# Will this change to a Trainium2 kernel pass its check?

The kernel runs 3 model parts in a row (bertb, ebf, cerebras) on the 8 cores of one Trainium2 chip. It is written with Tile and Bass and kept as a source tree under src/, which a build step joins into one file. The check builds it, runs it in the instruction-level simulator with the race detector on, and compares the outputs with a reference. The source before the change passes.

## The change

~~~diff
--- a/src/cerebras/project.py
+++ b/src/cerebras/project.py
@@ -9,14 +9,13 @@
     for a in range(2):
         pairs = [(w[:, c, 128 * a : 128 * a + 128], k.t["hx"][:, c, :]) for c in range(6)]
         accumulate(k.nc, k.arena.bank(bank + a, 128, T), pairs).then_inc(k.s.pe, 1)
-def emit(k, n):
+def emit(k, n, before):
     nc, s, t = k.nc, k.s, k.t
     bias = cols(t["bqk2"], 0, 4)
     tables.load(k, tables.LOG_EXP)
     k.regs["slot"] = consts.read(k, "bit", mybir.EngineType.PE, 1)
-    warm(k, 6, 10)
-    nc.tensor.wait_ge(s.dve, n.dve)
-    nc.tensor.wait_ge(s.act, n.act)
+    warm(k, 6, 3)
+    nc.tensor.wait_ge(s.dve, before)
     nc.tensor.wait_ge(s.rx["hand"], 16)
     for a in range(2):
         for c in range(6):
@@ -38,12 +37,14 @@
     nc.vector.tensor_scalar(t["kc"][:, 0, :], k.arena.bank(1, 128, T), bias[2], None, ALU.add).then_inc(s.dve, 1)
     nc.scalar.wait_ge(s.pe, n.pe + 2)
     nc.scalar.activation(out=t["kc"][:, 1, :], in_=k.arena.bank(2, 128, T), func=ACT.Identity, bias=bias[3]).then_inc(s.act, 1)
+    nc.tensor.wait_ge(s.dve, before + 12)
     transposed(k, "q", 3)
     nc.vector.wait_ge(s.pe, n.pe + 3)
     nc.vector.tensor_scalar(t["qc"][:, 0, :], k.arena.bank(3, 128, T), bias[0], SCALE, ALU.add, ALU.mult).then_inc(s.dve, 1)
     nc.scalar.wait_ge(s.pe, n.pe + 4)
     nc.scalar.activation(out=t["qc"][:, 1, :], in_=k.arena.bank(4, 128, T), func=ACT.Identity, bias=bias[1], scale=SCALE).then_inc(s.act, 1)
     w = k.u["cerebras_v"]
+    nc.tensor.wait_ge(s.dve, before + 18)
     for i in range(2):
         ps = k.arena.bank(5 + i, 128, T)
         accumulate(nc, ps, [(t["ones"][:, 0:128], t["rows2"][:, B_V : B_V + 256])], stop=False)
--- a/src/schedule.py
+++ b/src/schedule.py
@@ -141,16 +141,17 @@
     n = fold.keys_queries(k, n, column, 5)
     n = fold.values(k, n, 1)
     hand.send(k, n, rows, y1)
-    n = fold.weights(k, n, "kqv", ebf_plan.PE_END)
-    exchange.grant(k, "cer_free", dve=n.dve)
+    exchange.grant(k, "cer_free", pe=ebf_plan.PE_END, dve=n.dve)
     output.send(k, n)
     ebf_output.send(k, n)
     exchange.close(k, n, k.s.done[0])
     return n
 def cerebras(k, n, pid):
+    before = n.dve
+    n = fold.weights(k, n, "kqv", ebf_plan.PE_END)
     n = cer_load.masks(k, n)
     cer_load.residual(k, pid)
-    n = cer_project.emit(k, n)
+    n = cer_project.emit(k, n, before)
     n = cer_attend.emit(k, n)
     n = cer_out.emit(k, n)
     def outputs():
~~~

## Review

The change moves fold.weights into cerebras and lowers the PE waits in the project emit. What does src/schedule.py show about the order of emission around the moved call?

~~~text
$ cat -n src/schedule.py | sed -n '95,174p'
95	    step(4, 6)
96	    vec.load(k.nc, k.s, k.ins, k.t["vec_rows"], 0, 12)
97	    step(6, 8)
98	    vec.load(k.nc, k.s, k.ins, k.t["vec_rows"], 12, None)
99	    cer_load.columns(k, pid)
100	    load.own_last(k, pid)
101	    step(8, 10)
102	    k.nc.sync.wait_ge(k.s.rx["mix0a"], 16)
103	    step(10, 11)
104	def ebf(k, y, normed, pid):
105	    keys, values = ebf_project.keys_values(k, y, normed[0])
106	    ready = y.n.dve
107	    ebf_project.send(k, y, keys, values)
108	    n = y.n
109	    n = norms.norm_m0(k, n, bertb_plan.PE_END)
110	    normed = n.dve
111	    y = Tally(k, n)
112	    taps.merge(k, y, 0, 4)
113	    n = taps.prob_rows(k, y.n)
114	    rows = k.s.pool, n.pool
115	    y = Tally(k, gate.up(k, n, ready, normed))
116	    scaled = gate.scale(k, y)
117	    y.n = ebf_project.queries(k, y.n)
118	    queries = y.at("act")
119	    gained = gate.gains(k, y, scaled)
120	    attention = ebf_attend.Attention(k, y, rows)
121	    attention.begin(queries, scaled, gate.edges(k, y, gained[:1], slice(0, 7)))
122	    taps.late_pads(k, y, gained)
123	    pads = y.n.pool
124	    attention.run(gate.edges(k, y, gained, slice(7, 12)))
125	    exchange.grant(k, "hand_free", dve=y.n.dve)
126	    y.n = cer_load.zero(k, y.n)
127	    cer_load.rows(k, y.n, pid)
128	    stream.load(k.nc, k.s, [u for u in k.u.values() if u.after > ebf_plan.PE_PROJECT])
129	    merge.project(k, y)
130	    n = merge.emit(k, y.n, pads)
131	    n = fold.bias_column(k, n)
132	    column = n.dve
133	    n = mlp.norm_m(k, n)
134	    normed = n.dve
135	    n = mlp.turn(k, n, normed)
136	    n = mlp.up(k, n, n.dve)
137	    n = mlp.down(k, n)
138	    y1 = n.dve, n.act
139	    n = hand.norm_rows(k, n)
140	    rows = n.dve
141	    n = fold.keys_queries(k, n, column, 5)
142	    n = fold.values(k, n, 1)
143	    hand.send(k, n, rows, y1)
144	    n = fold.weights(k, n, "kqv", ebf_plan.PE_END)
145	    exchange.grant(k, "cer_free", dve=n.dve)
146	    output.send(k, n)
147	    ebf_output.send(k, n)
148	    exchange.close(k, n, k.s.done[0])
149	    return n
150	def cerebras(k, n, pid):
151	    n = cer_load.masks(k, n)
152	    cer_load.residual(k, pid)
153	    n = cer_project.emit(k, n)
154	    n = cer_attend.emit(k, n)
155	    n = cer_out.emit(k, n)
156	    def outputs():
157	        exchange.collect(k, "out0", output.SENDS, k.s.done[1], k.dram["y0"])
158	        exchange.collect(k, "out1", ebf_output.SENDS, k.s.done[1], k.dram["y1"])
159	    n = cer_mlp.emit(k, n, outputs)
160	    for i in range(2):
161	        n = cer_mlp.total(k, n, i)
162	        cer_output.send(k, n, i)
163	        exchange.collect(k, "out2" + "ab"[i], 1, k.s.done[1], k.t[f"y2_all{i}"])
164	    exchange.leave(k, 11, output.SENDS + ebf_output.SENDS + 2)
165	def store(nc, tc, pid, pairs):
166	    with tc.If(pid == 0):
167	        for out, src in pairs:
168	            nc.sync.dma_start(out=out, in_=src)
~~~

The order shows weights now follows output.send, ebf_output.send and exchange.close, while cer_free is granted before it. What does the project stage do in full, and which counts do its other waits use?

~~~text
$ cat -n src/cerebras/project.py | sed -n '1,75p'
1	from concourse import mybir
2	from src.cerebras.config import SCALE, T
3	from src.cerebras.plan import B_V
4	from src.common import consts, tables
5	from src.common.mm import accumulate, cols, warm
6	from src.common.types import ACT, ALU
7	def transposed(k, name, bank):
8	    w = k.u[f"cerebras_{name}"].tensor
9	    for a in range(2):
10	        pairs = [(w[:, c, 128 * a : 128 * a + 128], k.t["hx"][:, c, :]) for c in range(6)]
11	        accumulate(k.nc, k.arena.bank(bank + a, 128, T), pairs).then_inc(k.s.pe, 1)
12	def emit(k, n):
13	    nc, s, t = k.nc, k.s, k.t
14	    bias = cols(t["bqk2"], 0, 4)
15	    tables.load(k, tables.LOG_EXP)
16	    k.regs["slot"] = consts.read(k, "bit", mybir.EngineType.PE, 1)
17	    warm(k, 6, 10)
18	    nc.tensor.wait_ge(s.dve, n.dve)
19	    nc.tensor.wait_ge(s.act, n.act)
20	    nc.tensor.wait_ge(s.rx["hand"], 16)
21	    for a in range(2):
22	        for c in range(6):
23	            op = nc.tensor.transpose(k.arena.bank16(7 * a, 128, 128, 128 * c), t["hand_all"][:, a, 128 * c : 128 * c + 128], t["ident"][:])
24	        op.then_inc(s.pe, 1)
25	        src = k.arena.bank16(7 * a, 128, 768).rearrange("p (c r i) -> p c r i", c=6, r=8)
26	        dst = t["hx"][:].rearrange("p c (r a i) -> p c r a i", r=8, a=2)[:, :, :, a]
27	        engine = (nc.vector, nc.scalar)[a]
28	        engine.wait_ge(s.pe, n.pe + a + 1)
29	        if a:
30	            nc.scalar.copy(dst, src).then_inc(s.act, 1)
31	        else:
32	            nc.vector.tensor_copy(dst, src).then_inc(s.dve, 1)
33	    nc.tensor.wait_ge(s.dve, n.dve + 1)
34	    nc.tensor.wait_ge(s.act, n.act + 1)
35	    n = n._replace(pe=n.pe + 2, act=n.act + 1)
36	    transposed(k, "k", 1)
37	    nc.vector.wait_ge(s.pe, n.pe + 1)
38	    nc.vector.tensor_scalar(t["kc"][:, 0, :], k.arena.bank(1, 128, T), bias[2], None, ALU.add).then_inc(s.dve, 1)
39	    nc.scalar.wait_ge(s.pe, n.pe + 2)
40	    nc.scalar.activation(out=t["kc"][:, 1, :], in_=k.arena.bank(2, 128, T), func=ACT.Identity, bias=bias[3]).then_inc(s.act, 1)
41	    transposed(k, "q", 3)
42	    nc.vector.wait_ge(s.pe, n.pe + 3)
43	    nc.vector.tensor_scalar(t["qc"][:, 0, :], k.arena.bank(3, 128, T), bias[0], SCALE, ALU.add, ALU.mult).then_inc(s.dve, 1)
44	    nc.scalar.wait_ge(s.pe, n.pe + 4)
45	    nc.scalar.activation(out=t["qc"][:, 1, :], in_=k.arena.bank(4, 128, T), func=ACT.Identity, bias=bias[1], scale=SCALE).then_inc(s.act, 1)
46	    w = k.u["cerebras_v"]
47	    for i in range(2):
48	        ps = k.arena.bank(5 + i, 128, T)
49	        accumulate(nc, ps, [(t["ones"][:, 0:128], t["rows2"][:, B_V : B_V + 256])], stop=False)
50	        accumulate(nc, ps, [(t["hx"][:, c, 128 * i : 128 * i + 128], w.tensor[:, c, :]) for c in range(6)], start=False).then_inc(s.pe, 1)
51	        nc.scalar.wait_ge(s.pe, n.pe + 5 + i)
52	        nc.scalar.copy(t["vc"][:, i, :], ps).then_inc(s.act, 1)
53	    return n._replace(pe=n.pe + 6, dve=n.dve + 3, act=n.act + 4)
~~~

The order in src/schedule.py is known, but where fold.weights is defined is not. Which files define weights, keys_queries, values and bias_column?

~~~text
$ grep -rnE 'def (weights|keys_queries|values|bias_column|grant|close|leave|warm|transposed|accumulate|masks|residual|zero|rows)\b|cer_free|hand_free' src
src/ebf/hand.py:9:    exchange.granted(k, "hand_free")
src/ebf/load.py:7:def rows(k, pool):
src/schedule.py:125:    exchange.grant(k, "hand_free", dve=y.n.dve)
src/schedule.py:145:    exchange.grant(k, "cer_free", dve=n.dve)
src/common/mm.py:1:def accumulate(nc, out, pairs, start=True, stop=True, after=None):
src/common/mm.py:7:def warm(k, bank, n):
src/common/exchange.py:8:def grant(k, sem, pe=0, dve=0):
src/common/exchange.py:33:def close(k, n, done):
src/common/exchange.py:37:def leave(k, broadcasts, sends):
src/common/sems.py:18:RX = ("mix0a", "mix0b", "mix0c", "key", "val", "hand", "seg2", "mix2a", "mix2b", "row2a", "row2b", "sum2a", "sum2b", "out0", "out1", "out2a", "out2b", "kv_free", "hand_free", "cer_free")
src/cerebras/project.py:7:def transposed(k, name, bank):
src/cerebras/fold.py:7:def bias_column(k, n):
src/cerebras/fold.py:11:def keys_queries(k, n, dve, bank):
src/cerebras/fold.py:27:def values(k, n, bank):
src/cerebras/fold.py:38:def weights(k, n, names, pe):
src/cerebras/attend.py:41:    exchange.granted(k, "cer_free")
src/cerebras/load.py:11:def zero(k, n):
src/cerebras/load.py:15:def rows(k, n, pid):
src/cerebras/load.py:22:def masks(k, n):
src/cerebras/load.py:35:def residual(k, pid):
src/bertb/project.py:97:def values(k, n, c, i):
src/bertb/ffn.py:39:    def residual(self, i):
~~~

The grep places weights at src/cerebras/fold.py line 38 and the receiver of cer_free at src/cerebras/attend.py line 41. On which engine and in what amounts does weights increment, and what does it read, write and wait for?

~~~text
$ cat -n src/cerebras/fold.py | sed -n '1,60p'
1	from src.cerebras.config import SCALE
2	from src.cerebras.plan import B_V
3	from src.common import stream
4	from src.common.mm import accumulate, cols
5	from src.common.types import ALU
6	from src.common.vec import column
7	def bias_column(k, n):
8	    b = column("cerebras_b_a")
9	    k.nc.vector.tensor_copy(k.t["ba2"][:], k.t["vec"][:, b : b + 12]).then_inc(k.s.dve, 1)
10	    return n._replace(dve=n.dve + 1)
11	def keys_queries(k, n, dve, bank):
12	    nc, s, t = k.nc, k.s, k.t
13	    nc.tensor.wait_ge(s.dve, dve)
14	    for j, name in enumerate("qk"):
15	        w = k.u[f"cerebras_{name}"]
16	        stream.arrived(nc.tensor, s, w)
17	        for a in range(2):
18	            ps = k.arena.bank(bank, 128, 1, 2 * j + a)
19	            op = accumulate(nc, ps, [(w.tensor[:, c, 128 * a : 128 * a + 128], t["ba2"][:, c : c + 1]) for c in range(12)])
20	    op.then_inc(s.pe, 1)
21	    nc.vector.wait_ge(s.pe, n.pe + 1)
22	    bias = t["vec"][:, column("cerebras_b_q") : column("cerebras_b_k") + 2]
23	    nc.vector.tensor_tensor(t["bqk2"][:], k.arena.bank(bank, 128, 4), bias, ALU.add).then_inc(s.dve, 1)
24	    nc.vector.wait_ge(s.dve, n.dve + 1)
25	    nc.vector.tensor_scalar(t["bqk2"][:, 1:2], t["bqk2"][:, 1:2], SCALE, None, ALU.mult).then_inc(s.dve, 1)
26	    return n._replace(pe=n.pe + 1, dve=n.dve + 2)
27	def values(k, n, bank):
28	    nc, s, t = k.nc, k.s, k.t
29	    w = k.u["cerebras_v"]
30	    stream.arrived(nc.tensor, s, w)
31	    row = k.arena.bank(bank, 1, 256)
32	    accumulate(nc, row, [(t["ba2"][:, c : c + 1], w.tensor[:, c, :]) for c in range(12)]).then_inc(s.pe, 1)
33	    nc.vector.wait_ge(s.first["row2"], 48)
34	    nc.vector.wait_ge(s.pe, n.pe + 1)
35	    b_v = t["rows2"][0:1, B_V : B_V + 256]
36	    nc.vector.tensor_tensor(b_v, row, b_v, ALU.add).then_inc(s.dve, 1)
37	    return n._replace(pe=n.pe + 1, dve=n.dve + 1)
38	def weights(k, n, names, pe):
39	    nc, s = k.nc, k.s
40	    gain = cols(k.t["vec"], column("cerebras_g_a"), 12)
41	    nc.scalar.wait_ge(s.pe, pe)
42	    for j, name in enumerate(names):
43	        w = k.u[f"cerebras_{name}"].tensor
44	        for c in range(6):
45	            nc.scalar.mul(w[:, c], w[:, c], gain[c]).then_inc(s.act, 1)
46	            nc.vector.wait_ge(s.act, n.act + 6 * j + c + 1)
47	            nc.vector.scalar_tensor_tensor(w[:, c], w[:, c + 6], gain[c + 6], w[:, c], ALU.mult, ALU.add).then_inc(s.dve, 1)
48	    return n._replace(act=n.act + 6 * len(names), dve=n.dve + 6 * len(names))
~~~

The definition of grant is at src/common/exchange.py line 8 and close at line 33. What do they wait on, on which engine, and does close clear or reset any count?

~~~text
$ cat -n src/common/exchange.py | sed -n '1,60p'
1	from concourse import replica_groups as groups
2	N_CORE = 8
3	ARRIVED = 16
4	def scatter(k, out, in_, sem, pattern):
5	    k.nc.gpsimd.remote_dma_broadcast_einops(out, in_, remote_sem=k.s.rx[sem], local_sem=k.s.tx, rearrange=pattern)
6	def gather(k, out, in_, sem, pattern, left=None, **sizes):
7	    k.nc.gpsimd.remote_dma_broadcast_einops(out, in_, remote_sem=k.s.rx[sem], local_sem=left or k.s.tx, repeat=pattern, sizes=sizes or None)
8	def grant(k, sem, pe=0, dve=0):
9	    if pe:
10	        k.nc.gpsimd.wait_ge(k.s.pe, pe)
11	    if dve:
12	        k.nc.gpsimd.wait_ge(k.s.dve, dve)
13	    k.nc.gpsimd.remote_sem_update_broadcast(remote_sem=k.s.rx[sem], local_sem=k.s.granted)
14	def granted(k, sem):
15	    k.nc.gpsimd.wait_ge(k.s.rx[sem], ARRIVED)
16	def arms(k):
17	    for arm in k.nc.gpsimd.switch_core_id(n=128):
18	        rank = arm.logical % N_CORE
19	        phys = groups.logical_to_physical_core_id(arm.logical - rank)
20	        to = type(arm.pa).from_phys(phys)
21	        mask = groups.get_dma_mask_from_physical(arm.pa.phys, phys)
22	        def send(out, in_, sem):
23	            k.nc.gpsimd.remote_dma(
24	                out_ap=out, in_ap=in_, remote_sem=k.s.rx[sem], local_sem=k.s.sent, pid=to.pnc, routing_id=to.rid, dma_engine_mask=mask
25	            )
26	        yield rank, send
27	def collect(k, sem, count, done, buffer):
28	    k.nc.gpsimd.clobber_nop([k.nc.gpsimd.lower_ap(buffer[:])])
29	    for arm in k.nc.gpsimd.switch_core_id(n=128):
30	        if arm.logical % N_CORE == 0:
31	            k.nc.gpsimd.wait_ge(k.s.rx[sem], count * sum(engines(r) for r in range(N_CORE)))
32	    k.nc.gpsimd.nop().then_inc(done, 1)
33	def close(k, n, done):
34	    for sem, count in ((k.s.pe, n.pe), (k.s.act, n.act), (k.s.dve, n.dve)):
35	        k.nc.gpsimd.wait_ge(sem, count)
36	    k.nc.gpsimd.nop().then_inc(done, 1)
37	def leave(k, broadcasts, sends):
38	    for arm in k.nc.gpsimd.switch_core_id(n=128):
39	        k.nc.gpsimd.wait_ge(k.s.sent, engines(arm.logical % N_CORE) * sends)
40	    k.nc.gpsimd.wait_ge(k.s.tx, ARRIVED * broadcasts)
41	    k.nc.gpsimd.wait_ge(k.s.keys, ARRIVED * 2)
42	    k.nc.gpsimd.wait_ge(k.s.granted, ARRIVED * 3)
43	def engines(rank):
44	    return 16 if rank < 4 else 8
~~~

The grep shows granted for cer_free at src/cerebras/attend.py line 41. What remote write does that grant protect, and what does attend wait for?

~~~text
$ cat -n src/cerebras/attend.py | sed -n '1,80p'
1	from concourse import bass
2	from src.cerebras.config import T
3	from src.common import exchange, softmax
4	from src.common.mm import accumulate
5	from src.common.types import ALU
6	MASKS = (2, 0, 1)
7	def where(k, u):
8	    slot = k.regs["slot"]
9	    return ((slot, slot), (1, 0), (0, 1))[u]
10	def emit(k, n):
11	    nc, s, t = k.nc, k.s, k.t
12	    soft = lambda c: t["soft"][:, c : c + 1]
13	    flat = lambda name: t[name][:].rearrange("p s q -> p (s q)")
14	    nc.tensor.wait_ge(s.dve, n.dve)
15	    nc.tensor.wait_ge(s.act, n.act)
16	    for u in range(3):
17	        slot, tile = where(k, u)
18	        q, keys = flat("qc")[:, bass.ds(slot * T + tile * 128, 128)], flat("kc")[:, bass.ds(slot * T, T)]
19	        accumulate(nc, k.arena.bank(u, 128, T), [(t["ident"][:], t["mask"][:, MASKS[u], :]), (q, keys)]).then_inc(s.pe, 1)
20	        nc.vector.wait_ge(s.pe, n.pe + u + 1)
21	        softmax.neg_max(nc, soft(u), k.arena.bank(u, 128, T), s.dve)
22	        nc.scalar.wait_ge(s.dve, n.dve + u + 1)
23	        softmax.exponential(nc, t["prob2"][:, u, :], k.arena.bank(u, 128, T), soft(u), soft(3 + u), s.act)
24	    for u in range(3):
25	        nc.vector.wait_ge(s.act, n.act + u + 1)
26	        nc.vector.reciprocal(soft(3 + u), soft(3 + u)).then_inc(s.dve, 1)
27	        nc.vector.wait_ge(s.dve, n.dve + 4 + 2 * u)
28	        nc.vector.tensor_scalar(t["prob2"][:, u, :], t["prob2"][:, u, :], soft(3 + u), None, ALU.mult).then_inc(s.dve, 1)
29	        nc.tensor.wait_ge(s.dve, n.dve + 5 + 2 * u)
30	        for i in range(2):
31	            op = nc.tensor.transpose(k.arena.bank16(5 + u, 128, 128, 128 * i), t["prob2"][:, u, 128 * i : 128 * i + 128], t["ident"][:])
32	        op.then_inc(s.pe, 1)
33	        nc.scalar.wait_ge(s.pe, n.pe + 4 + u)
34	        nc.scalar.copy(t["prob2T"][:, u].rearrange("p i q -> p (i q)"), k.arena.bank16(5 + u, 128, T)).then_inc(s.act, 1)
35	    for u in range(3):
36	        nc.tensor.wait_ge(s.act, n.act + 4 + u)
37	        values = lambda i: t["vc"][:, i, bass.ds(where(k, u)[0] * 128, 128)]
38	        accumulate(nc, k.arena.bank(u, 128, 128), [(values(i), t["prob2T"][:, u, i, :]) for i in range(2)]).then_inc(s.pe, 1)
39	        nc.vector.wait_ge(s.pe, n.pe + 7 + u)
40	        nc.vector.tensor_copy(t["mix_own"][:, 128 * u : 128 * u + 128], k.arena.bank(u, 128, 128)).then_inc(s.dve, 1)
41	    exchange.granted(k, "cer_free")
42	    for part, sem, dve in ((slice(0, 256), "mix2a", 11), (slice(256, 384), "mix2b", 12)):
43	        nc.gpsimd.wait_ge(s.dve, n.dve + dve)
44	        exchange.gather(k, t["mix_all"][:, :, part], t["mix_own"][:, part], sem, "R p f -> S p R f")
45	    return n._replace(pe=n.pe + 9, dve=n.dve + 12, act=n.act + 6)
~~~

The project emit waits for rx hand and reads hand_all. What do the instructions of src/ebf/hand.py leave pending when the moved call starts?

~~~text
$ cat -n src/ebf/hand.py | sed -n '1,50p'
1	from src.common import exchange, norm
2	from src.common.mm import halves, warm
3	from src.ebf.config import EPS
4	def norm_rows(k, n):
5	    nc, s, t = k.nc, k.s, k.t
6	    m, x = 32, t["y1"][0:32, :]
7	    nc.gpsimd.wait_ge(s.keys, exchange.ARRIVED)
8	    nc.gpsimd.wait_ge(s.tx, 64)
9	    exchange.granted(k, "hand_free")
10	    norm.stats(nc, s, n.dve, halves(x), t["stat"], m, 0, EPS, t["par"], [(s.dve, n.dve), (s.act, n.act)])
11	    norm.apply(nc, s, n.dve + 4, n.pool + 1, t["xhat3"][:], x, t["stat"], m, 0)
12	    return n._replace(dve=n.dve + 5, pool=n.pool + 1)
13	def send(k, n, dve, y1):
14	    warm(k, 2, 14)
15	    k.nc.gpsimd.wait_ge(k.s.dve, dve)
16	    exchange.gather(k, k.t["hand_all"][:], k.t["xhat3"][:], "hand", "R (a i) f -> S (R i) a f", k.s.keys, a=2)
17	    k.nc.gpsimd.wait_ge(k.s.dve, y1[0])
18	    k.nc.gpsimd.wait_ge(k.s.act, y1[1])
19	    exchange.gather(k, k.dram["y1_all"][:, :], k.t["y1"][0:32, :], "seg2", "R p f -> S (R p) f")
~~~

Each name costs 6 ACT and 6 DVE increments, tensor waits n.dve + 1 before transposed, and cer_free guards a gather into mix_all. Open hazards: memory that mix_all shares with other tiles, PSUM banks 0 and 7, and PE_END. The project stage imports from src.cerebras.plan. Which tiles does src/cerebras/plan.py place, and at what offsets?

~~~text
$ cat -n src/cerebras/plan.py | sed -n '1,62p'
1	from concourse import bass
2	from src.common import arena as A
3	from src.common.stream import Unit, by_chunks
4	from src.common.types import BF16, F32
5	from src.cerebras.config import COLS, D, HID, T
6	from src.ebf import plan as before
7	PE_PROJECT = before.PE_END
8	PE_ATTEND = PE_PROJECT + 8
9	PE_OUT = PE_ATTEND + 9
10	PE_NORM = PE_OUT + 2
11	PE_SUM = PE_NORM + 24
12	PE_END = PE_SUM + 2
13	B_V, B_O, B_DOWN = 0, 256, 448
14	FROM_BEFORE = ("ident", "ones", "vec", "par", "bit", "stat", "hand_all", "rows2", "bqk2")
15	def early(arena):
16	    return A.table(
17	        arena, A.WORK, A.END,
18	        [
19	            ("rows2", [128, 640], BF16, 9632),
20	            ("ba2", [128, 12], BF16, 35488),
21	            ("bqk2", [128, 4], F32, 35520),
22	        ],
23	    )
24	def tensors(arena):
25	    return A.table(
26	        arena, A.WORK, A.END,
27	        [
28	            ("hx", [128, 6, T], BF16, 0),
29	            ("kc", [128, 2, T], BF16, 10912),
30	            ("qc", [128, 2, T], BF16, 11936),
31	            ("vc", [128, 2, T], BF16, 13216),
32	            ("mask", [128, 3, T], BF16, 28448),
33	            ("prob2", [128, 3, T], BF16, 14240),
34	            ("prob2T", [128, 3, 2, 128], BF16, 15776),
35	            ("mix_own", [128, 384], BF16, 17312),
36	            ("xs2", [128, 2, COLS], BF16, 18080),
37	            ("row_own", [128, 2, COLS + 12], BF16, 18848),
38	            ("soft", [128, 8], F32, 19680),
39	            ("mix_all", [128, 8, 384], BF16, 19712),
40	            ("row_all", [128, 8, 2, COLS + 12], BF16, 25856),
41	            ("xhat4", [128, 2, D], BF16, 32416),
42	            ("y2_all0", [128, D], BF16, 32416),
43	            ("y2_all1", [128, D], BF16, 35488),
44	            ("h4T", [128, 12, T], BF16, 38560),
45	            ("hid4T", [128, 6, T], BF16, 44704),
46	            ("part", [128, 2, D], BF16, 47776),
47	            ("sum_all", [128, 8, 2, COLS], BF16, 53920),
48	            ("y2", [128, 2, COLS], BF16, 60064),
49	        ],
50	    )
51	def units(ins, pid):
52	    out = []
53	    for i, name in enumerate("kqv"):
54	        w = ins[f"cerebras_w_{name}"][:, bass.ds(pid % 2 * 128, 256)].rearrange("(k p) n -> p k n", p=128)
55	        out.append(Unit(f"cerebras_{name}", [128, 12, 256], by_chunks(w, 6), PE_PROJECT + 2 * i + 4))
56	    rows = lambda name: ins[f"cerebras_w_{name}"][:, :].rearrange("(k p) n -> p k n", p=128)
57	    out.append(Unit("cerebras_o", [128, 12, COLS], by_chunks(rows("o"), 6), PE_NORM))
58	    for b in range(2):
59	        out.append(Unit(f"cerebras_up{b}", [128, 6, HID], by_chunks(rows("up")[:, 6 * b : 6 * b + 6], 3), PE_SUM))
60	    for b in range(2):
61	        out.append(Unit(f"cerebras_down{b}", [128, 6, 768], by_chunks(rows("down")[:, :, 768 * b : 768 * b + 768], 3), PE_SUM))
62	    return out
~~~

src/cerebras/plan.py imports the plan of src.ebf as before and takes PE_END from it. What lies around PE_END in src/ebf/plan.py, and which memory does the ebf plan give to its tiles?

~~~text
$ cat -n src/ebf/plan.py | sed -n '1,80p'
1	from concourse import bass
2	from src.bertb import plan as before
3	from src.common import arena as A
4	from src.common.stream import Unit, by_chunks
5	from src.common.types import BF16, F32
6	from src.ebf.config import D, LOC, MID, OWN
7	def attend_flow():
8	    out, local = [("score", 0), ("taps", 0)], [("taps", 1), ("taps", 2), ("project", 0), ("project", 1)]
9	    for p in range(6):
10	        out += [("product", 2 * p - 2)] * (p > 0) + [("score", p + 1)] * (p < 5) + [("turn", 2 * p)]
11	        out += local[p : p + 1] + [("product", 2 * p - 1)] * (p > 0) + [("turn", 2 * p + 1)]
12	    return out + [("product", 10), ("product", 11)]
13	PE_KEYS = before.PE_END
14	PE_GATE = PE_KEYS + 8
15	PE_QUERIES = PE_GATE + 27
16	PE_ATTEND = PE_QUERIES + 6
17	ATTEND = attend_flow()
18	AFTER = {step: PE_ATTEND + i + 1 for i, step in enumerate(ATTEND)}
19	PE_PROJECT = PE_ATTEND + len(ATTEND)
20	PE_MERGE = PE_PROJECT + 8
21	PE_NORM_M = PE_MERGE + 5
22	PE_UP = PE_NORM_M + 2
23	PE_DOWN = PE_UP + 12
24	PE_HAND = PE_DOWN + 2
25	PE_END = PE_HAND + 2
26	B_V, B_MERGE, B_DOWN = 0, 768, 1536
27	PB = 1552
28	def tensors(arena):
29	    diagonals = A.table(arena, A.DIAG, A.WORK, [("dg7", [128, 12, 7, 128], BF16, 0), ("dg3", [128, 12, 3, 128], BF16, 21504)])
30	    return diagonals | A.table(
31	        arena, A.WORK, A.END,
32	        [
33	            ("rows1", [128, 2304], BF16, 0),
34	            ("mixn", [128, D], BF16, 4608),
35	            ("mixT1", [128, 6, LOC], BF16, 6144),
36	            ("aT", [128, 12, LOC], BF16, 9632),
37	            ("uT", [128, 12, LOC], BF16, 12512),
38	            ("cT", [128, 12, LOC], BF16, 15392),
39	            ("sq", [128, 12, LOC], BF16, 18272),
40	            ("mean_g", [128, LOC], F32, 21152),
41	            ("var_g", [LOC, 2], F32, 21632),
42	            ("diag_g", [LOC, LOC], F32, 27840),
43	            ("gated", [128, 12, MID], BF16, 22112),
44	            ("pairT", [128, 12, MID], BF16, 24576),
45	            ("mT", [128, 12, 128], BF16, 15392),
46	            ("ones_f", [128, 128], F32, 74592),
47	            ("prob", [128, 2, D], BF16, 29344),
48	            ("probT", [128, 2, 6, 128], BF16, 32416),
49	            ("key_all", [128, 8, 6, OWN], BF16, 35648),
50	            ("value_all", [128, 6, D], BF16, 44864),
51	            ("xhat", [LOC, D], BF16, 54080),
52	            ("haT", [128, 6, LOC], BF16, 55616),
53	            ("hgT", [128, 6, LOC], BF16, 57056),
54	            ("key_own", [128, 6, OWN], BF16, 58496),
55	            ("value_own", [OWN, D], BF16, 59648),
56	            ("qT", [128, 6, 128], BF16, 61184),
57	            ("x2", [OWN, D], BF16, 65792),
58	            ("xhat2", [OWN, D], BF16, 67328),
59	            ("h2T", [128, 6, OWN], BF16, 68864),
60	            ("hid1T", [128, 12, 128], BF16, 18464),
61	            ("y1", [OWN, D], BF16, 61184),
62	            ("hand_all", [128, 2, D], BF16, 62720),
63	            ("max_sum", [LOC, 24], F32, 28320),
64	            ("biased", [LOC, 2, D], F32, 62720),
65	            ("sel", [LOC, 128], BF16, 74336),
66	            ("ha_own", [128, 6, 128], BF16, 68672),
67	            ("xhat3", [32, D], BF16, 54080),
68	        ],
69	    )
70	def units(ins, pbpad, pid):
71	    w = lambda name, c0, c1: ins[f"ebf_w_{name}"][:, c0:c1].rearrange("(k p) n -> p k n", p=128)
72	    rows = lambda name, r0, r1: ins[f"ebf_w_{name}"][r0:r1, :].rearrange("(k p) n -> p k n", p=128)
73	    def bias(b):
74	        window = lambda q, r, n: bass.AP(pbpad, pid * -32 + (224 + 256 * q + r + 6 * b * PB), [[1, n], [PB, 6], [1, D]])
75	        parts = [(slice(40 * q + r, 40 * q + r + n), window(q, r, n)) for q in range(3) for r, n in ((0, 32), (32, 8))]
76	        return Unit(f"ebf_bias{b}", [LOC, 6, D], parts, AFTER[(("score", 3), ("turn", 11))[b]])
77	    part = lambda b, done, *own: Unit(f"ebf_in{b}", [128, 6, D], by_chunks(w("in", D * b, D * b + D), 3), PE_GATE + done, *own)
78	    values, attended = before.PE_VEC, before.AFTER["turn", 1, 0]
79	    out = [
80	        Unit("ebf_k", [128, 6, D], by_chunks(w("k", 0, D), 3), PE_KEYS + 7),
~~~

mix_all spans 19712 to 25856 in WORK. Where do WORK and the slots lie relative to one another in src/common/arena.py?

~~~text
$ cat -n src/common/arena.py | sed -n '1,33p'
1	from src.common.types import BF16, F32, U8
2	BASE = 16512
3	SLOT = 9216
4	N_SLOT = 11
5	CONST = BASE + N_SLOT * SLOT
6	CONST_BYTES = 4096
7	DIAG = CONST + CONST_BYTES
8	DIAG_BYTES = 30720
9	WORK = DIAG + DIAG_BYTES
10	END = 229344
11	BANK = 512
12	class Arena:
13	    def __init__(self, nc, stack):
14	        self.nc = nc
15	        stack.enter_context(nc.sbuf_tensor("slab", [128, END - BASE], U8))
16	        self.psum = nc.alloc_psum_tensor("psum", [128, 8 * BANK], F32)
17	        self.psum16 = self.psum[:].bitcast(BF16)
18	    def place(self, name, shape, dtype, offset):
19	        assert BASE <= offset and offset % 32 == 0, (name, offset)
20	        return self.nc.alloc_sbuf_tensor_at(name, shape, dtype, offset=offset)
21	    def bank(self, b, rows, cols, lo=0, row0=0):
22	        return self.psum[row0 : row0 + rows, b * BANK + lo : b * BANK + lo + cols]
23	    def bank16(self, b, rows, cols, lo=0):
24	        return self.psum16[0:rows, 2 * b * BANK + lo : 2 * b * BANK + lo + cols]
25	def table(arena, base, limit, rows):
26	    out = {}
27	    for name, shape, dtype, offset in rows:
28	        size = 4 if dtype == F32 else 2
29	        for n in shape[1:]:
30	            size *= n
31	        assert base + offset + size <= limit, (name, base + offset + size, limit)
32	        out[name] = arena.place(name, shape, dtype, base + offset)
33	    return out
~~~

The dropped s.act wait matters only if ACT work is not already behind s.dve; hand.norm_rows passes dve and act counts to norm.stats. On which engine does norm.stats take those waits?

~~~text
$ cat -n src/common/norm.py | sed -n '1,30p'
1	from src.common.types import ACT, ALU
2	MEAN, VAR, RSTD, SHIFT = 12, 13, 14, 15
3	REGION = 16
4	def stats(nc, s, dve, x, stat, m, base, eps, par, there=()):
5	    st = stat[0:m, base : base + 12].rearrange("p (a b) -> p a b", a=2)
6	    for i in range(2):
7	        if there:
8	            nc.vector.wait_ge(*there[i])
9	        nc.vector.bn_stats(out=st[:, i, :], in_=x[:, i, :]).then_inc(s.dve, 1)
10	    nc.vector.wait_ge(s.dve, dve + 2)
11	    nc.vector.bn_aggr(out=stat[0:m, base + MEAN : base + VAR + 1], in_=st).then_inc(s.dve, 1)
12	    rstd(nc, s, dve + 3, stat, m, base, eps, par)
13	def rstd(nc, s, dve, stat, m, base, eps, par):
14	    col = lambda c: stat[0:m, base + c : base + c + 1]
15	    nc.vector.wait_ge(s.dve, dve)
16	    nc.vector.tensor_scalar(col(VAR), col(VAR), eps, None, ALU.add).then_inc(s.dve, 1)
17	    nc.gpsimd.wait_ge(s.dve, dve + 1)
18	    nc.gpsimd.tensor_tensor(col(RSTD), col(VAR), par[0:m, 4:5], ALU.pow).then_inc(s.pool, 1)
19	def shift_op(nc, s, pool, stat, m, base):
20	    col = lambda c: stat[0:m, base + c : base + c + 1]
21	    nc.gpsimd.wait_ge(s.pool, pool)
22	    nc.gpsimd.tensor_scalar(col(SHIFT), col(MEAN), col(RSTD), -1.0, ALU.mult, ALU.mult).then_inc(s.pool, 1)
23	def apply(nc, s, dve, pool, out, x, stat, m, base):
24	    col = lambda c: stat[0:m, base + c : base + c + 1]
25	    nc.vector.wait_ge(s.dve, dve)
26	    nc.vector.wait_ge(s.pool, pool)
27	    nc.vector.tensor_scalar(out, x, col(MEAN), col(RSTD), ALU.subtract, ALU.mult).then_inc(s.dve, 1)
28	def normalize(nc, s, out, x, stat, m, base):
29	    col = lambda c: stat[0:m, base + c : base + c + 1]
30	    nc.scalar.activation(out=out, in_=x, func=ACT.Identity, bias=col(SHIFT), scale=col(RSTD)).then_inc(s.act, 1)
~~~

norm.stats takes both y1 waits on DVE. Banks 7 and 0 are overwritten by the hand transposes once PE has waited for before. Which engines read the last banks in mlp.down, and which reads hid1T at 18464?

~~~text
$ cat -n src/ebf/mlp.py | sed -n '1,63p'
1	from src.common import hidden, norm, stream, transpose
2	from src.common.mm import accumulate, cols, halves, pair, warm
3	from src.common.types import ACT
4	from src.common.vec import column
5	from src.ebf.config import D, EPS, OWN
6	from src.ebf.plan import B_DOWN
7	def norm_m(k, n):
8	    nc, s, t = k.nc, k.s, k.t
9	    x = pair(k.arena, 4, OWN)
10	    norm.stats(nc, s, n.dve, x, t["stat"], OWN, 0, EPS, t["par"], [(s.pe, n.pe - 1), (s.pe, n.pe)])
11	    norm.apply(nc, s, n.dve + 4, n.pool + 1, halves(t["xhat2"][:]), x, t["stat"], OWN, 0)
12	    nc.scalar.wait_ge(s.dve, n.dve + 5)
13	    nc.scalar.copy(halves(t["x2"][:]), x).then_inc(s.act, 1)
14	    return n._replace(dve=n.dve + 5, pool=n.pool + 1, act=n.act + 1)
15	def turn(k, n, dve):
16	    nc, s, t = k.nc, k.s, k.t
17	    warm(k, 6, 9)
18	    nc.tensor.wait_ge(s.dve, dve)
19	    transpose.to_psum(nc, s, k.arena, t["xhat2"], t["ident"], OWN, (0, 1))
20	    outs = [t["h2T"][:, c, :] for c in range(6)]
21	    gain, bias = cols(t["vec"], column("ebf_g_m"), 6), cols(t["vec"], column("ebf_b_m"), 6)
22	    nc.vector.wait_ge(s.pe, n.pe + 1)
23	    transpose.out_dve(nc, s, k.arena, outs, gain, bias, OWN, 0)
24	    nc.scalar.wait_ge(s.pe, n.pe + 2)
25	    transpose.out_act(nc, s, k.arena, outs, gain, bias, OWN, 1)
26	    return n._replace(dve=n.dve + 3, act=n.act + 3, pe=n.pe + 2)
27	def up(k, n, dve):
28	    nc, s, t = k.nc, k.s, k.t
29	    bias = cols(t["vec"], column("ebf_b_mup"), 12)
30	    warm(k, 6, 3)
31	    nc.tensor.wait_ge(s.dve, dve)
32	    nc.tensor.wait_ge(s.act, n.act)
33	    for h in range(12):
34	        w = k.u[f"ebf_up{h // 6}"]
35	        if h % 6 == 0:
36	            stream.arrived(nc.tensor, s, w)
37	        ps, free = k.arena.bank(h % 4, 128, OWN), (s.act, n.act + h - 3) if h >= 4 else None
38	        weights = lambda c: w.tensor[:, c, 128 * (h % 6) : 128 * (h % 6) + 128]
39	        pairs = [(weights(c), t["h2T"][:, c, :]) for c in range(6)]
40	        hidden.chunk(k, ps, pairs, free, n.pe + h + 1, t["hid1T"][:, h, 0:OWN], ACT.Silu, bias[h])
41	    return n._replace(pe=n.pe + 12, act=n.act + 12)
42	def down(k, n):
43	    nc, s, t = k.nc, k.s, k.t
44	    for b in range(2):
45	        ps = pair(k.arena, 6, 128)[:, b]
46	        part = slice(384 * b, 384 * b + 384)
47	        accumulate(nc, ps, [(t["ident"][0:OWN, :], t["x2"][:, part])], stop=False)
48	        accumulate(nc, ps, [(t["ones"][:, 0:128], t["rows1"][:, B_DOWN + 384 * b : B_DOWN + 384 * b + 384])], start=False, stop=False)
49	    for b in range(2):
50	        for h in range(12):
51	            w = k.u[f"ebf_down{h // 6}"]
52	            if b == 0:
53	                if h % 6 == 0:
54	                    stream.arrived(nc.tensor, s, w)
55	                nc.tensor.wait_ge(s.act, n.act + h - 11)
56	            part = w.tensor[:, h % 6, 384 * b : 384 * b + 384]
57	            op = accumulate(nc, pair(k.arena, 6, 128)[:, b], [(t["hid1T"][:, h, :], part)], start=False, stop=h == 11)
58	        op.then_inc(s.pe, 1)
59	    nc.vector.wait_ge(s.pe, n.pe + 1)
60	    nc.vector.tensor_copy(t["y1"][:, 0:384], pair(k.arena, 6, OWN)[:, 0]).then_inc(s.dve, 1)
61	    nc.scalar.wait_ge(s.pe, n.pe + 2)
62	    nc.scalar.copy(t["y1"][:, 384:], pair(k.arena, 6, OWN)[:, 1]).then_inc(s.act, 1)
63	    return n._replace(pe=n.pe + 2, dve=n.dve + 1, act=n.act + 1)
~~~

Does the changed kernel pass the check?

## Verdict

1. The change moves fold.weights behind the first block's close, grants cer_free before the folding, and makes PE wait for before instead of the ACT and DVE counts.
2. Grant: weights held the ACT wait for PE_END, and the DVE count included it. Now grant waits on s.pe PE_END and s.dve. mix_all covers WORK 19712 to 25856. hid1T ends at 18464 + 3072 = 21536; its reader mlp.down is PE work before PE_END. The slots and CONST lie outside WORK (arena.py), so folding cannot touch mix_all.
3. Folded weights: src/cerebras/project.py line 33 waits for n.dve + 1, where n.dve includes the 18 increments of weights, and DVE does its copy after the folding. The waits before + 12 and before + 18 are then already met; transposed cannot read unfolded weights.
4. Banks: the last ACT read in mlp.down, bank 7, is waited for by DVE in norm.stats, so before covers it.
5. Deadlock: ACT waits for PE_END, met in the first block; close on gpsimd waits only for first-block counts.
6. The mix_all guard weighs most, and it holds. Not opened, among others: the bodies of ebf/output.py and common/hidden.py, a small remaining risk.

Forecast: passes.

## The check

~~~text
tile_stack_bertb_ebf_cerebras.py: 49 modules, 2334 lines
Relative error of output 0 in the simulator: 3.541e-03
Relative error of output 1 in the simulator: 5.659e-03
Relative error of output 2 in the simulator: 6.470e-03
1 passed
~~~

## What the pass rests on

The result showed a pass with three output errors below one percent. Safety seems to rest on the DVE wait ahead of transposed k, the first readers of folded weights and hx. Does taking only that wait away make the check fail?

The line nc.tensor.wait_ge(s.dve, n.dve + 1) in src/cerebras/project.py makes PE wait for the DVE additions of fold.weights and for the DVE copy of half of hx. The moved call places those additions after before, so the early PE wait no longer covers them. The next wait, for n.act + 1, follows ACT alone, and ACT never waits for DVE in weights. Without the line, the matmuls of transposed k read cerebras_k and hx while nothing orders the DVE writes, and before + 12 comes only after them. The kernel should fail with a data race.

~~~diff
--- a/src/cerebras/project.py
+++ b/src/cerebras/project.py
@@ -29,7 +29,6 @@
             nc.scalar.copy(dst, src).then_inc(s.act, 1)
         else:
             nc.vector.tensor_copy(dst, src).then_inc(s.dve, 1)
-    nc.tensor.wait_ge(s.dve, n.dve + 1)
     nc.tensor.wait_ge(s.act, n.act + 1)
     n = n._replace(pe=n.pe + 2, act=n.act + 1)
     transposed(k, "k", 1)
~~~

A data race: the race detector likely names a PE matmul of transposed k against a DVE write of hx or cerebras_k. If DVE lags far, a bad read of hx is likely reported first.

~~~text
tile_stack_bertb_ebf_cerebras.py: 49 modules, 2333 lines
E   concourse.bass_interp.WorkerRaceCondition: Worker process crashed during simulation: 2 (exit code 1), 3 (exit code 1), 4 (exit code 1), 5 (exit code 1), 6 (exit code 1), 7 (exit code 1), 8 (exit code 1)
E   Worker 2 raised bass_rust.RaceCondition: Single-core race (core 1)
E   READ(timed_kernel/hx_173) without proper synchronization with prior op WRITE(timed_kernel/hx_173) which is DVE instruction #283, but this READ is only synchronized with DVE instructions through #262.
E   Prior Instruction I-4983 : DVE TensorCopy wait:S[pe]>=195 out=[dt.bfloat16@timed_kernel/hx_173_set:[[1536, 128], [32, 48], [1, 16]]] in=[dt.bfloat16@psum_set:[[8192, 128], [1, 768]]]  update:S[dve]++1 layer=timed_kernel
E   Current Instruction I-4993 :  PE Matmult wait:S[act]>=177 out=[dt.float32@psum_set+512:[[4096, 128], [1, 256]]] in=[dt.bfloat16@timed_kernel/hx_173_set:[[1536, 128], [1, 256]], dt.bfloat16@timed_kernel/cerebras_k_244_set:[[3072, 128], [1, 128]]] start_tensor_calc=True stop_tensor_calc=False tile_size=(128, 128) tile_position=(0, 0)  layer=timed_kernel
E   Prior WRITE AP: PhysicalAccessPattern(ap=[[1536, 128], [32, 48], [1, 16]], offset=0, dtype=dt.bfloat16, dynamic_ap_info=None, memref='timed_kernel/hx_173', memsetref='timed_kernel/hx_173_set', shape_register=None, bass_ap=None)
E   Current READ AP: PhysicalAccessPattern(ap=[[1536, 128], [1, 256]], offset=0, dtype=dt.bfloat16, dynamic_ap_info=None, memref='timed_kernel/hx_173', memsetref='timed_kernel/hx_173_set', shape_register=None, bass_ap=None)
E   Shadow view of prior WRITE:2411
E   Shadow view of current READ:453
E   Prior Instruction Traceback:
E     File "test_sim_stack_bertb_ebf_cerebras.py", line 1161, in test_tile_stack_bertb_ebf_cerebras
E       _rtest()
E     File "test_sim_stack_bertb_ebf_cerebras.py", line 867, in test_tile_stack_bertb_ebf_cerebras
E       _ret = tile_stack_bertb_ebf_cerebras_kernel(tc, ins, outs)
E     File "src/main.py:15, in tile_stack_bertb_ebf_cerebras_kernel
E       schedule__run(tc, ins, outs)
E     File "src/schedule.py:45, in schedule__run
E       schedule__cerebras(k, n, pid)
E     File "src/schedule.py:154, in schedule__cerebras
E       n = cerebras_project__emit(k, n, before)
E     File "src/cerebras/project.py:31, in cerebras_project__emit
E       nc.vector.tensor_copy(dst, src).then_inc(s.dve, 1)
E   Current Instruction Traceback:
E     File "test_sim_stack_bertb_ebf_cerebras.py", line 1161, in test_tile_stack_bertb_ebf_cerebras
E       _rtest()
E     File "test_sim_stack_bertb_ebf_cerebras.py", line 867, in test_tile_stack_bertb_ebf_cerebras
E       _ret = tile_stack_bertb_ebf_cerebras_kernel(tc, ins, outs)
E     File "src/main.py:15, in tile_stack_bertb_ebf_cerebras_kernel
E       schedule__run(tc, ins, outs)
E     File "src/schedule.py:45, in schedule__run
E       schedule__cerebras(k, n, pid)
E     File "src/schedule.py:154, in schedule__cerebras
E       n = cerebras_project__emit(k, n, before)
E     File "src/cerebras/project.py:34, in cerebras_project__emit
E       cerebras_project__transposed(k, "k", 1)
E     File "src/cerebras/project.py:11, in cerebras_project__transposed
E       common_mm__accumulate(k.nc, k.arena.bank(bank + a, 128, cerebras_config__T), pairs).then_inc(k.s.pe, 1)
E     File "src/common/mm.py:3, in common_mm__accumulate
E       op = nc.tensor.matmul(out, lhsT, rhs, start=start and i == 0, stop=stop and i == len(pairs) - 1)
E   caused by RuntimeError: in instruction I-4993: OpDebugInfo(OpDebugInfoData { op_name: None, tensorizer_id: None, filename: Some("tile_stack_bertb_ebf_cerebras.py"), lineno: Some(67), bass_funcname: Some("common_mm__accumulate"), kernel_name: Some("test_tile_stack_bertb_ebf_cerebras:timed_kernel"), 
E   (The other workers' errors are in this exception's `raised`, and on stderr.)
1 failed
~~~

## Why

In src/cerebras/project.py, PE waits for s.dve at n.dve + 1 before the first matmul of transposed k. DVE issues its fold.weights additions to cerebras_k, cerebras_q and cerebras_v ahead of the copy into hx that brings the count there, so that one wait covers both; before + 12 and before + 18 are lower counts. With that line removed, the run ended in a RaceCondition on core 1: PE read hx while synchronized with DVE only through #262, and the copy was #283. The report names hx, not cerebras_k, so the run does not isolate the folding. Nor does it isolate the earlier cer_free grant, which now waits for PE_END itself. In these sources, the PE wait for the DVE copy into hx also stood behind the folding; without it, the read of hx raced.

Read before the verdict: src/schedule.py:95-174, src/cerebras/project.py:1-75, src/cerebras/fold.py:1-60, src/common/exchange.py:1-60, src/cerebras/attend.py:1-80, src/ebf/hand.py:1-50, src/cerebras/plan.py:1-62, src/ebf/plan.py:1-80, src/common/arena.py:1-33, src/common/norm.py:1-30, src/ebf/mlp.py:1-63.
